# Will this change to a Trainium2 kernel pass its check?

The kernel runs 3 model parts in a row (vith, minicpm2, bitnet) on the 8 cores of one Trainium2 chip. It is written with Tile and Bass and kept as a source tree under src/, which a build step joins into one file. The check builds it, runs it in the instruction-level simulator with the race detector on, and compares the outputs with a reference. The source before the change passes.

## The change

~~~diff
--- a/src/bitnet/plan.py
+++ b/src/bitnet/plan.py
@@ -16,13 +16,13 @@
     Load("b_wu", "bitnet_w_up", "(p k) n -> p k n"),
 ]
 def plan(a):
-    a.buf("b_kn", (P, PAIRS // 4, 4, c.HD), BF16, "v_qkv", "v_ffnB")
+    a.buf("b_kn", (P, PAIRS // 4, 4, c.HD), BF16, "v_qkv", "m_ffnA2")
     a.buf("b_kT", (P, PAIRS, PAST), BF16, "v_out", "b_attn")
     a.buf("b_vn", (PAST, PAIRS, c.HD), BF16, "m_qkvB", "b_attn")
     a.buf("b_wqkv", (P, c.TILES, Q_OWN + 2 * KV_OWN), BF16, "m_qkvA", "b_qkv")
-    a.buf("b_wo", (P, c.TILES, Q_OWN), BF16, "m_ffnB", "b_out")
+    a.buf("b_wo", (P, c.TILES, Q_OWN), BF16, "m_ffnA", "b_out")
     a.buf("b_wg", (P, c.TILES, FF_OWN), BF16, "m_ffnB", "b_ffn")
-    a.buf("b_wu", (P, c.TILES, FF_OWN), BF16, "b_out", "b_ffn", over="v_hidden")
+    a.buf("b_wu", (P, c.TILES, FF_OWN), BF16, "b_attn", "b_ffn")
     a.buf("b_wd", (c.FF_P, CORES, c.FF_TILES, Q_OWN), BF16, "b_attn", "end")
     a.buf("b_rope", (P, P), BF16, "start", "b_attn")
     a.buf("b_gm", (c.T, Q_OWN), BF16, "start", "b_out")
--- a/src/common/down.py
+++ b/src/common/down.py
@@ -7,10 +7,9 @@
 def hidden(k, cfg, g, f):
     last = f == cfg.FF_TILES - 1
     return k.buf(f"{cfg.name}_last{g.name}")[:] if last else k.buf(f"{cfg.name}_hid{g.name}")[:, f, :]
-def partial(k, cfg, g, w, w_tile, part):
-    nc, tokens, hid = k.nc, g.tokens, [hidden(k, cfg, g, f) for f in range(cfg.FF_TILES)]
-    tiles = (*(k.buf(f"{cfg.name}_{n}{g.name}") for n in ("hid", "last")), w_tile, part)
-    for a in range(0, cfg.TILES, PAIR):
+def partial(k, name, moving, w, buffers, part):
+    nc, (rows, tokens), n = k.nc, moving[0].shape, part.shape[2]
+    for a in range(0, n, PAIR):
         bank, acc = k.banks.whole("mm", (P, PAIR, tokens))
         out = part[:, :, a : a + PAIR, :].rearrange("p s m t -> p m s t")
         moved = acc.rearrange("p m (s t) -> p m s t", s=CORES)
@@ -18,14 +17,18 @@
             groups = []
             for m in range(PAIR):
                 cols = slice((a + m) * P, (a + m + 1) * P)
-                groups.append((acc[:, m, :], [(w[: cfg.FF_P, f, cols], hid[f]) for f in range(cfg.FF_TILES)]))
+                groups.append((acc[:, m, :], [(w[:rows, i, cols], x) for i, x in enumerate(moving)]))
             if not a:
                 return accumulate_last(nc, groups)
             return [accumulate(nc, *g) for g in groups][-1]
         def move(on_dve):
             return nc.vector.tensor_copy(out, moved) if on_dve else nc.scalar.copy(out, moved)
-        k.pipeline.step("down", (bank, *tiles), fill, move)
+        k.pipeline.step(name, (bank, *buffers, part), fill, move)
         yield
+def project(k, cfg, g, w, w_tile, part):
+    moving = [hidden(k, cfg, g, f) for f in range(cfg.FF_TILES)]
+    buffers = [k.buf(f"{cfg.name}_{n}{g.name}") for n in ("hid", "last")]
+    yield from partial(k, "down", moving, w, (*buffers, w_tile), part)
 def folded(k, recv):
     tiles, mine = recv.shape[2], recv.shape[3]
     acc = k.bank("ac", (P, tiles, mine))
--- a/src/common/softmax.py
+++ b/src/common/softmax.py
@@ -21,7 +21,7 @@
         k.nc.tensor.transpose(ps[:, b, :], it.p[:, b * P : (b + 1) * P], k.buf("ident")[:])
     it.pT = k.scratch((P, 4, P), BF16, "pT", 2)
     k.copy(it.pT[:, : it.blocks, :], ps)
-def attend(k, cfg, chunks, blocks_of, scores, values, out_of, done):
+def attend(k, cfg, chunks, blocks_of, scores, values, out_of, done=lambda t: None):
     heads = cfg.HEADS
     items = [Item(t, h, blocks_of(t)) for t in chunks for h in range(heads)]
     rows = {t: Rows(k, cfg, out_of(t)) for t in chunks}
--- a/src/minicpm2/attention.py
+++ b/src/minicpm2/attention.py
@@ -1,6 +1,5 @@
 from src.common import softmax
-from src.common.dims import CORES, P
-from src.common.exchange import box, scatter_mix
+from src.common.dims import P
 from src.minicpm2.config import C as c
 def query(k, h):
     rows = slice(c.HD, P) if h == 1 else slice(0, c.HD)
@@ -15,9 +14,5 @@
         nc.tensor.matmul(ps[:, here], lhsT=k.buf("ident")[:], rhs=k.buf("causal")[:], start=False, stop=True)
     def out_of(t):
         return mix[:, t - g.first, :].rearrange("p (h e) -> p h e", h=c.HEADS)
-    def done(t):
-        if t == g.range[-1]:
-            out = box(k, f"{g.name}1", CORES, c.COLS)[: g.mine]
-            scatter_mix(k, out, mix[:])
-    yield from softmax.attend(k, c, g.range, lambda t: t + 1, scores, lambda it, b: k.buf("m_v")[:, b, :], out_of, done)
+    yield from softmax.attend(k, c, g.range, lambda t: t + 1, scores, lambda it, b: k.buf("m_v")[:, b, :], out_of)
 
--- a/src/minicpm2/config.py
+++ b/src/minicpm2/config.py
@@ -3,4 +3,5 @@
 TURNED = 32
 Q, K = C.COLS, C.HD
 IN_TILES = 10
+MIX_P, MIX_TILES = 96, Q // 96
 
--- a/src/minicpm2/ffn.py
+++ b/src/minicpm2/ffn.py
@@ -26,7 +26,7 @@
         yield
 def run(k, g):
     yield from up(k, g)
-    yield from down.partial(k, c, g, k.buf("m_wdown"), k.buf("m_wdown"), k.buf("m_part"))
+    yield from down.project(k, c, g, k.buf("m_wdown"), k.buf("m_wdown"), k.buf("m_part"))
 def send(k, g):
     scatter_tiles(k, arrived(k, g), k.buf("m_part")[:])
 def arrived(k, g):
--- a/src/minicpm2/out_proj.py
+++ b/src/minicpm2/out_proj.py
@@ -1,10 +1,25 @@
-from src.common import norms, residual, vectors
-from src.common.dims import CORES
-from src.common.exchange import box, tiles
+from src.common import down, norms, vectors
+from src.common.dims import BF16, CORES, P
+from src.common.exchange import box, scatter_tiles, tiles
+from src.common.residual import add_scaled
 from src.minicpm2.config import C as c
+from src.minicpm2.config import MIX_P, MIX_TILES
+def turn(k, g):
+    mix, out = k.buf(f"m_mix{g.name}"), k.buf(f"m_mixT{g.name}")
+    ps = k.bank("tr", (MIX_P, MIX_TILES, g.tokens), BF16)
+    for t in range(g.chunks):
+        for i in range(MIX_TILES):
+            k.nc.tensor.transpose(ps[:, i, t * P : (t + 1) * P], mix[:, t, i * MIX_P : (i + 1) * MIX_P], k.buf("ident")[:])
+    k.copy(out[:], ps)
 def project(k, g):
-    mix = box(k, f"{g.name}1", c.D)[: g.mine]
-    yield from residual.project(k, c, mix, [k.buf("m_wo0"), k.buf("m_wo1")], k.buf(f"m_mixT{g.name}"), k.buf(f"m_x{g.name}")[:], k.buf(f"m_x1{g.name}")[:])
+    turn(k, g)
+    yield
+    mixT, w, part = k.buf(f"m_mixT{g.name}"), k.buf("m_wo"), k.buf("m_sum")
+    yield from down.partial(k, "out", [mixT[:, i, :] for i in range(MIX_TILES)], w, (mixT, w), part)
+    scatter_tiles(k, box(k, f"{g.name}1", CORES, c.TILES, g.mine), part[:])
+def finish(k, g):
+    acc = down.folded(k, box(k, f"{g.name}1", CORES, c.TILES, g.mine))
+    add_scaled(k, k.buf(f"m_x1{g.name}")[:], acc, c.Y_SCALE, k.buf(f"m_x{g.name}")[:])
 def normalize(k, g):
     x1, h2 = k.buf(f"m_x1{g.name}")[:], k.buf(f"m_h2{g.name}")[:]
     k.nc.vector.tensor_mul(h2, x1, norms.over_tokens(vectors.cols(k, "minicpm2_g_m"), g.mine))
--- a/src/minicpm2/plan.py
+++ b/src/minicpm2/plan.py
@@ -3,16 +3,17 @@
 from src.common.groups import GROUPS
 from src.common.stream import Load
 from src.minicpm2.config import C as c
-from src.minicpm2.config import K, Q, TURNED
+from src.minicpm2.config import K, MIX_P, MIX_TILES, Q, TURNED
 ALL = ("core_a", "core_b", "hbm")
 SHARDS = {f"minicpm2_{n}": (None, ALL) for n in ("w_q", "w_k", "w_v", "w_gate", "w_up")}
-SHARDS["minicpm2_w_down"] = (ALL, None)
+SHARDS |= {f"minicpm2_{n}": (ALL, None) for n in ("w_o", "w_down")}
 VECTORS = [("minicpm2_g_a", c.TILES, P), ("minicpm2_g_m", c.TILES, P)]
 LOADS = [
     Load("m_wqkv", "minicpm2_w_q", cols=(0, Q)),
     Load("m_wqkv", "minicpm2_w_k", cols=(Q, Q + K)),
     Load("m_wqkv", "minicpm2_w_v", cols=(Q + K, Q + 2 * K)),
 ]
+OUT_LOADS = [Load("m_wo", "minicpm2_w_o", p=MIX_P)]
 DOWN_LOADS = [Load("m_wdown", "minicpm2_w_down", p=c.FF_P)]
 PHASES = {"A": ("v_ffnB", "m_qkvA", "m_qkvB", "m_ffnA", "m_ffnB"), "B": ("m_qkvA", "m_qkvB", "m_ffnA2", "b_attn", "b_out")}
 def plan(a):
@@ -21,9 +22,9 @@
     a.buf("m_perm", (P, P), BF16, "start", "m_qkvB")
     a.buf("m_sign", (P, 3), F32, "start", "v_attn")
     a.buf("m_wqkv", (P, c.TILES, Q + 2 * K), BF16, "v_qkv", "m_qkvB")
-    for half in range(2):
-        a.buf(f"m_wo{half}", (P, c.TILES // 2, c.D), BF16, "v_out", "m_ffnA2")
-    a.buf("m_wgu", (P, 2, c.TILES, c.FF_TILES * c.FF_P), BF16, "m_qkvA", "b_attn", over="v_hidden")
+    a.buf("m_wo", (MIX_P, MIX_TILES, c.D), BF16, "v_qkv", "m_ffnA2")
+    a.buf("m_sum", (P, CORES, c.TILES, GROUPS[0].mine), BF16, "m_qkvB", "m_ffnA2")
+    a.buf("m_wgu", (P, 2, c.TILES, c.FF_TILES * c.FF_P), BF16, "v_out", "b_attn")
     a.buf("m_wdown", (c.FF_P, c.FF_TILES, c.D), BF16, "v_ffnA", "b_out")
     a.buf("m_qA", (P, c.T), BF16, "m_qkvA", "m_qkvB")
     a.buf("m_qB", (c.HD, c.T), BF16, "m_qkvA", "m_qkvB")
@@ -35,16 +36,12 @@
         a.buf(f"m_x{g.name}", (P, c.TILES, n), BF16, arrive, "m_ffnA2")
         a.buf(f"m_h{g.name}", (P, c.TILES, n), BF16, arrive, attn)
         a.buf(f"m_mix{g.name}", (P, g.chunks, c.COLS), BF16, attn, out)
-        a.buf(f"m_mixT{g.name}", (P, c.TILES, n), BF16, out, out)
+        a.buf(f"m_mixT{g.name}", (MIX_P, MIX_TILES, g.tokens), BF16, out, out)
         a.buf(f"m_x1{g.name}", (P, c.TILES, n), F32, out, leave)
         a.buf(f"m_h2{g.name}", (P, c.TILES, n), BF16, out, ffn)
         down.plan(a, c, g, *{"A": ("m_ffnA", "m_ffnA"), "B": ("m_ffnB2", "b_out")}[g.name])
         a.buf(f"m_y{g.name}", (P, c.TILES, n), BF16, leave, "b_ffn")
         a.buf(f"m_rows{g.name}", (n, c.D + (1024 if g is GROUPS[0] else 0)), BF16, leave, "b_ffn")
-def load_out(k, stream, half):
-    tile, n = k.buf(f"m_wo{half}"), c.TILES // 2
-    src = k.ins["minicpm2_w_o"].rearrange("(p k) n -> p k n", p=P)[:, half * n : (half + 1) * n, :]
-    stream.fill(tile, [(tile[:], src)])
 def load_hidden(k, stream):
     tile = k.buf("m_wgu")
     copies = [(tile[:, i], k.ins[n].rearrange("(k p) n -> p k n", p=P)) for i, n in enumerate(("minicpm2_w_gate", "minicpm2_w_up"))]
--- a/src/schedule.py
+++ b/src/schedule.py
@@ -78,33 +78,29 @@
 WINDOWS = [
     900, *[430] * 7,
     *[350] * 3, *[300] * 4,
-    *[350] * 4, *[350] * 5, *[400] * 7,
+    *[400] * 3, *[280] * 4, *[250] * 7,
     500, 400, 400, 400, 700, 700, *[400] * 4, *[400] * 6, 0,
 ]
 def load_later(k, stream):
     issue = lambda loads: lambda: stream.issue(loads)
-    out = lambda half: lambda: m_plan.load_out(k, stream, half)
     hidden, values, down = (lambda f=f: f(k, stream) for f in (m_plan.load_hidden, b_cache.load_values, b_plan.load_down))
-    first, b = (out(0), out(1), hidden, issue(m_plan.DOWN_LOADS)), b_plan.LOADS
+    first, b = (hidden, issue(m_plan.DOWN_LOADS)), b_plan.LOADS
     stream.later(WINDOWS, *first, issue(b[:3]), values, issue(b[3:4]), issue(b[4:5]), issue(b[5:]), down)
 def vith_middle(k, stream):
     b_cache.load_keys(k, stream)
-    stream.issue(m_plan.LOADS)
+    stream.issue(m_plan.LOADS + m_plan.OUT_LOADS)
     load_later(k, stream)
-    run(v_attention.run(k))
+    run(weave(v_attention.run(k), *spread(v_ffn.fold_bias(k), 1)))
     stream.window()
     run(v_out_proj.project(k, A))
     run(weave(v_out_proj.normalize(k, A), *spread(v_out_proj.project(k, B), 1)))
     k.keys = b_cache.turn_keys(k)
-    fill = chain(call(v_ffn.fold_bias, k), limit(k.keys, 5))
-    run(weave(v_out_proj.normalize(k, B), *spread(fill, 1, times=3, count=2)))
-    keep_warm(k, 2)
+    run(weave(v_out_proj.normalize(k, B), *spread(limit(k.keys, 5), 1, times=3, count=2)))
 def vith_to_minicpm2(k, stream):
     scale = m_qkv.scale_weights(k)
     run(weave(v_ffn.run(k, A), *spread(stream.windows(7), 2), *spread(scale, 1, times=6, count=2)))
     first = chain(call(v_handover.finish, k, A), m_norm_in.run(k, A))
     run(weave(v_ffn.run(k, B), (5, first, 2), (6, first, 1), (7, first, 0)))
-    run(k.keys)
     run(weave(m_qkv.heads(k, A), *spread(stream.windows(3), 3)))
     v_handover.finish(k, B)
     second = m_norm_in.run(k, B)
@@ -112,16 +108,20 @@
     loads = stream.windows(4)
     run(weave(m_attention.run(k, A), (1, second, 1), (2, second, 0), *spread(loads, 4)))
 def minicpm2(k, stream):
-    project, norms = m_out_proj.project(k, A), m_out_proj.normalize(k, A)
-    project = weave(project, *spread(stream.windows(4), 1))
-    run(weave(m_qkv.heads(k, B), (2, chain(project, limit(norms, 1)), 0), (3, norms, 1), (4, norms, 0)))
-    ffn = m_ffn.run(k, A)
-    run(weave(m_attention.run(k, B), *spread(ffn, 3), *spread(stream.windows(5), 4)))
+    run(m_out_proj.project(k, A))
+    heads = weave(m_qkv.heads(k, B), *spread(stream.windows(3), 2))
+    run(limit(heads, 4))
+    norms, ffn = m_out_proj.normalize(k, A), m_ffn.run(k, A)
+    m_out_proj.finish(k, A)
+    run(limit(norms, 1), weave(heads, (1, norms, 0)))
+    run(weave(m_attention.run(k, B), *spread(ffn, 3), *spread(stream.windows(4), 5)))
+    run(limit(ffn, 2), m_out_proj.project(k, B))
     run(weave(ffn, *spread(stream.windows(7), 1)))
     m_ffn.send(k, A)
-    run(m_out_proj.project(k, B))
+    m_out_proj.finish(k, B)
     rows = chain(*(v_handover.turn_rows(k, g) for g in (A, B)))
     run(weave(m_out_proj.normalize(k, B), *spread(rows, 1, times=2, count=2)))
+    run(k.keys)
     run(b_norm_in.run(k))
 def minicpm2_to_bitnet(k, stream):
     ffn = m_ffn.run(k, B)
--- a/src/vith/ffn.py
+++ b/src/vith/ffn.py
@@ -12,6 +12,7 @@
     acc = k.bank("st", (P, n))
     for f in range(n):
         accumulate(nc, acc[:, f : f + 1], [(w[:, i, f * P : (f + 1) * P], b[:, i : i + 1]) for i in range(c.TILES)])
+        yield
     nc.vector.tensor_add(k.buf("v_bup")[:], acc, vectors.cols(k, "vith_b_up"))
 def up(k, g):
     nc, h = k.nc, box(k, f"{g.name}0", CORES, c.TILES, g.mine)
@@ -29,6 +30,6 @@
 def run(k, g):
     part = k.buf("v_part")
     yield from up(k, g)
-    yield from down.partial(k, c, g, plan.w_down(k), k.buf("v_hidden"), part)
+    yield from down.project(k, c, g, plan.w_down(k), k.buf("v_hidden"), part)
     scatter_tiles(k, box(k, f"{g.name}1", CORES, c.TILES, g.mine), part[:])
 
~~~

## Review

The diff rewrites the minicpm2 output projection in src/minicpm2/out_proj.py so that partial sums go through down.partial and scatter_tiles into box(f"{g.name}1"). The generator partial itself lies in src/common/down.py. What shapes do partial and folded in that file assume?

~~~text
$ cat -n src/common/down.py | sed -n '1,70p'
1	from src.common.dims import BF16, CORES, P
2	from src.common.matmul import accumulate, accumulate_last, fold
3	PAIR = 2
4	def plan(arena, cfg, g, first, last):
5	    arena.buf(f"{cfg.name}_hid{g.name}", (cfg.FF_P, cfg.FF_TILES - 1, g.tokens), BF16, first, last)
6	    arena.buf(f"{cfg.name}_last{g.name}", (cfg.FF_P, g.tokens), BF16, first, last)
7	def hidden(k, cfg, g, f):
8	    last = f == cfg.FF_TILES - 1
9	    return k.buf(f"{cfg.name}_last{g.name}")[:] if last else k.buf(f"{cfg.name}_hid{g.name}")[:, f, :]
10	def partial(k, cfg, g, w, w_tile, part):
11	    nc, tokens, hid = k.nc, g.tokens, [hidden(k, cfg, g, f) for f in range(cfg.FF_TILES)]
12	    tiles = (*(k.buf(f"{cfg.name}_{n}{g.name}") for n in ("hid", "last")), w_tile, part)
13	    for a in range(0, cfg.TILES, PAIR):
14	        bank, acc = k.banks.whole("mm", (P, PAIR, tokens))
15	        out = part[:, :, a : a + PAIR, :].rearrange("p s m t -> p m s t")
16	        moved = acc.rearrange("p m (s t) -> p m s t", s=CORES)
17	        def fill():
18	            groups = []
19	            for m in range(PAIR):
20	                cols = slice((a + m) * P, (a + m + 1) * P)
21	                groups.append((acc[:, m, :], [(w[: cfg.FF_P, f, cols], hid[f]) for f in range(cfg.FF_TILES)]))
22	            if not a:
23	                return accumulate_last(nc, groups)
24	            return [accumulate(nc, *g) for g in groups][-1]
25	        def move(on_dve):
26	            return nc.vector.tensor_copy(out, moved) if on_dve else nc.scalar.copy(out, moved)
27	        k.pipeline.step("down", (bank, *tiles), fill, move)
28	        yield
29	def folded(k, recv):
30	    tiles, mine = recv.shape[2], recv.shape[3]
31	    acc = k.bank("ac", (P, tiles, mine))
32	    fold(k.nc, acc.rearrange("p m t -> p (m t)"), k.buf("ident")[:], [recv[:, r, :, :].rearrange("p m t -> p (m t)") for r in range(CORES)])
33	    return acc
~~~

The lines show that down.partial splits the token axis of acc by CORES into part, and folded sums CORES rows of recv; boxes and waits are not in this file. The diff sizes m_sum with GROUPS[0].mine for both groups, imported in its plan hunk from src/common/groups.py. Are mine, tokens and chunks equal for A and B?

~~~text
$ cat -n src/common/groups.py | sed -n '1,40p'
1	from dataclasses import dataclass
2	from src.common.dims import CORES, OWN, P
3	@dataclass(frozen=True)
4	class Group:
5	    name: str
6	    first: int
7	    chunks: int
8	    @property
9	    def tokens(self):
10	        return self.chunks * P
11	    @property
12	    def mine(self):
13	        return self.chunks * OWN
14	    @property
15	    def cols(self):
16	        return slice(self.first * P, self.first * P + self.tokens)
17	    @property
18	    def range(self):
19	        return range(self.first, self.first + self.chunks)
20	A, B = Group("A", 0, 2), Group("B", 2, 2)
21	GROUPS = (A, B)
22	def group_of(t):
23	    return next(g for g in GROUPS if t in g.range)
24	def in_order(gathered, i, g):
25	    return gathered[:, :, i, :].rearrange("p r (t j) -> p t r j", t=g.chunks)
26	def by_owner(gathered, i):
27	    return gathered[:, :, i, :]
28	assert CORES * OWN == P
~~~

Both groups have 2 chunks, so mine is 2*OWN in each and the m_sum shape fits both. in_order (line 25) regroups owner-major columns r,(t j) as t,r,j, while the new turn writes mixT chunk by chunk. The diff replaces scatter_mix by scatter_tiles, both from src/common/exchange.py: which tokens does each send to which core?

~~~text
$ cat -n src/common/exchange.py | sed -n '1,80p'
1	from dataclasses import dataclass
2	from src.common.dims import BF16, F32, P, WORLD
3	BOXES = {
4	    "A0": (P, 3072),
5	    "A1": (P, 3840),
6	    "B0": (P, 3072),
7	    "B1": (P, 3072),
8	    "X": (P, 320),
9	}
10	SCALES = {"A": 0, "B": 32}
11	FLOATS = {"scales": (64, 256), "sums": (8, 96)}
12	def plan(arena, first, last):
13	    for name, (p, cols) in BOXES.items():
14	        arena.buf(f"box_{name}", (p, cols), BF16, first, last)
15	    for name, shape in FLOATS.items():
16	        arena.buf(f"box_{name}", shape, F32, first, last)
17	@dataclass
18	class Move:
19	    out: object
20	    src: object
21	    how: dict
22	def gather(out, src, pattern):
23	    return Move(out, src, dict(repeat=pattern))
24	def scatter(out, src, pattern):
25	    return Move(out, src, dict(rearrange=pattern))
26	class Wire:
27	    def __init__(self, k, stack, sends, dram):
28	        self.dram = {name: k.nc.dram_tensor(name, list(shape), BF16) for name, shape in dram.items()}
29	        boxes = [k.buf(f"box_{name}")[:] for name in (*BOXES, *FLOATS)]
30	        whole = [t[tuple(slice(None) for _ in t.shape)] for t in self.dram.values()]
31	        self.cc = stack.enter_context(k.tc.collective(replica_groups=WORLD, shared_outs=[*boxes, *whole], sems=sends))
32	        self.sems = list(self.cc.sems)
33	    def take(self):
34	        return self.sems.pop(0)
35	    def begin(self, *moves):
36	        return self._add((self.take(), 0, []), moves)
37	    def finish(self, begun, *moves):
38	        sem, total, outs = self._add(begun, moves)
39	        self.cc.wait_inc(sem, total, acquire=outs)
40	    def send(self, *moves):
41	        self.finish(self.begin(*moves))
42	    def _add(self, begun, moves):
43	        sem, total, outs = begun
44	        for m in moves:
45	            total += self.cc.remote_dma_broadcast_einops(m.out, m.src, remote_sem=sem, **m.how)
46	        return sem, total, [*outs, *(m.out for m in moves)]
47	    @property
48	    def sent(self):
49	        return self.cc.last_trigger
50	def box(k, name, *dims):
51	    n, letters = 1, "abcd"[: len(dims)]
52	    for d in dims:
53	        n *= d
54	    v = k.buf(f"box_{name}")[:, :n]
55	    if len(dims) == 1:
56	        return v
57	    sizes = dict(zip(letters[:-1], dims))
58	    return v.rearrange(f"p ({' '.join(letters)}) -> p {' '.join(letters)}", **sizes)
59	def tiles(out, src):
60	    flat = src.rearrange("p m t -> p (m t)")
61	    return gather(out.rearrange("p r m t -> p r (m t)"), flat, "R p f -> S p R f")
62	def scale_row(k, group, n):
63	    at = SCALES[group]
64	    return k.buf("box_scales")[at : at + 1, : n * 8].rearrange("p (r m) -> p r m", m=n)
65	def scales(k, group, row):
66	    return gather(scale_row(k, group, row.shape[1]), row, "R p n -> S p R n")
67	def sums(k, row):
68	    return gather(k.buf("box_sums")[:], row, "R p n -> S (R p) n")
69	def scatter_tiles(k, out, src):
70	    flat = lambda t: t.rearrange("p r m t -> p r (m t)")
71	    k.wire.send(scatter(flat(out), flat(src), "R p S f -> S p R f"))
72	def scatter_mix(k, out, src):
73	    k.wire.send(scatter(out, src, "R (S j) t n -> S (t j) R n"))
~~~

scatter_mix takes rows (S j) of each chunk t, so core S gets OWN rows of every chunk; scatter_tiles sends the S-th run of columns that partial cut. With mixT written chunk by chunk in turn, S=0 would hold 2*OWN rows of the first chunk: open, wrong tokens. Also open: box reuse, semaphore supply, memory, PSUM banks, stream windows. Where are in_order, by_owner, box and sends used?

~~~text
$ grep -rnE 'in_order|by_owner|box\(k|sends|wire\.(begin|finish|send)|scatter_tiles|chunk_order|def bank|MIX_|CORES, WORLD|OWN =' src
src/minicpm2/norm_in.py:8:    begun = k.wire.begin(tiles(box(k, f"{g.name}0", CORES, n, g.mine), x))
src/minicpm2/attention.py:20:            out = box(k, f"{g.name}1", CORES, c.COLS)[: g.mine]
src/minicpm2/ffn.py:3:from src.common.exchange import box, scatter_tiles
src/minicpm2/ffn.py:4:from src.common.groups import by_owner
src/minicpm2/ffn.py:8:    nc, h, w = k.nc, box(k, f"{g.name}0", CORES, c.TILES, g.mine), k.buf("m_wgu")
src/minicpm2/ffn.py:13:        accumulate(nc, gate, [(w[:, 0, m, cols], by_owner(h, m)) for m in range(c.TILES)])
src/minicpm2/ffn.py:24:        accumulate(nc, rise, [(w[:, 1, m, cols], by_owner(h, m)) for m in range(c.TILES)])
src/minicpm2/ffn.py:31:    scatter_tiles(k, arrived(k, g), k.buf("m_part")[:])
src/minicpm2/ffn.py:33:    return box(k, "A1", CORES, c.TILES, g.mine)
src/minicpm2/out_proj.py:6:    mix = box(k, f"{g.name}1", c.D)[: g.mine]
src/minicpm2/out_proj.py:11:    begun = k.wire.begin(tiles(box(k, f"{g.name}0", CORES, c.TILES, g.mine), h2))
src/minicpm2/qkv.py:4:from src.common.groups import in_order
src/minicpm2/qkv.py:16:    return in_order(box(k, f"{g.name}0", CORES, n, g.mine), m % n, g)
src/schedule.py:132:    b_norm_in.in_order(k)
src/common/groups.py:24:def in_order(gathered, i, g):
src/common/groups.py:26:def by_owner(gathered, i):
src/common/groups.py:28:assert CORES * OWN == P
src/common/dims.py:11:OWN = 16
src/common/exchange.py:27:    def __init__(self, k, stack, sends, dram):
src/common/exchange.py:31:        self.cc = stack.enter_context(k.tc.collective(replica_groups=WORLD, shared_outs=[*boxes, *whole], sems=sends))
src/common/exchange.py:50:def box(k, name, *dims):
src/common/exchange.py:69:def scatter_tiles(k, out, src):
src/common/exchange.py:71:    k.wire.send(scatter(flat(out), flat(src), "R p S f -> S p R f"))
src/common/exchange.py:73:    k.wire.send(scatter(out, src, "R (S j) t n -> S (t j) R n"))
src/common/norms.py:33:    k.wire.finish(begun, scales(k, group, turn(k, r)))
src/common/kernel.py:10:    def bank(self, ring, shape, dtype=F32):
src/vith/handover.py:9:    acc = down.folded(k, box(k, f"{g.name}1", CORES, c.TILES, g.mine))
src/vith/attention.py:22:    out = box(k, f"{g.name}1", CORES, c.COLS)[: g.mine]
src/vith/ffn.py:3:from src.common.exchange import box, scatter_tiles
src/vith/ffn.py:4:from src.common.groups import by_owner
src/vith/ffn.py:17:    nc, h = k.nc, box(k, f"{g.name}0", CORES, c.TILES, g.mine)
src/vith/ffn.py:22:        accumulate(nc, acc, [(w_up[:, i, cols], by_owner(h, i)) for i in range(c.TILES)])
src/vith/ffn.py:33:    scatter_tiles(k, box(k, f"{g.name}1", CORES, c.TILES, g.mine), part[:])
src/vith/out_proj.py:6:    mix = box(k, f"{g.name}1", c.D)[: g.mine]
src/vith/out_proj.py:12:    begun = k.wire.begin(tiles(box(k, f"{g.name}0", CORES, c.TILES, g.mine), h2))
src/bitnet/config.py:10:Q_OWN, KV_OWN = C.D // CORES, KV * C.HD // CORES
src/bitnet/config.py:11:FF_OWN = 3456 // CORES
src/bitnet/norm_in.py:15:    begun = k.wire.begin(tiles(box(k, "A0", CORES, n, OWN), h))
src/bitnet/norm_in.py:21:    k.wire.finish(begun, scales(k, "A", norms.turn(k, r)))
src/bitnet/norm_in.py:25:    k.wire.send(scatter(box(k, "X", Q_OWN), rows, "R j (S n) -> S (R j) n"))
(54 lines in all)
~~~

src/minicpm2/ffn.py:13 and 24 feed h, box 0 from line 8, through by_owner, so FFN columns are owner-major; src/minicpm2/qkv.py:16 uses in_order, which likely leaves queries and mix chunk by chunk. That points to wrong tokens but leaves memory, semaphore order and windows open. The diff also reorders minicpm2 in src/schedule.py. What phases, windows and sends does the old file set?

~~~text
$ cat -n src/schedule.py | sed -n '26,105p'
26	from src.vith import attention as v_attention
27	from src.vith import ffn as v_ffn
28	from src.vith import handover as v_handover
29	from src.vith import norm_in as v_norm_in
30	from src.vith import out_proj as v_out_proj
31	from src.vith import plan as v_plan
32	from src.vith import qkv as v_qkv
33	from src.vith.config import C as V
34	PHASES = [
35	    "start", "v_qkv", "v_attn", "v_out", "v_ffnA", "v_ffnB",
36	    "m_qkvA", "m_qkvB", "m_ffnA", "m_ffnA2", "m_ffnB", "m_ffnB2", "b_qkv", "b_attn", "b_out", "b_ffn", "end",
37	]
38	DRAM = {"y0": (V.T, V.D), "y1": (M.T, M.D)}
39	SENDS = 25
40	def program(k, stack):
41	    stream, k.pipeline = Stream(k), Pipeline(k)
42	    vith_start(k, stream)
43	    k.wire = Wire(k, stack, SENDS, DRAM)
44	    vith_middle(k, stream)
45	    vith_to_minicpm2(k, stream)
46	    minicpm2(k, stream)
47	    minicpm2_to_bitnet(k, stream)
48	    bitnet(k, stream)
49	def vith_start(k, stream):
50	    pid = k.nc.gpsimd.partition_id()
51	    v_norm_in.load(k)
52	    v_norm_in.load_gains(k)
53	    stream.issue(v_plan.QKV_LOADS)
54	    v_norm_in.load_bias(k)
55	    vectors.load(k)
56	    m_rope.load(k)
57	    b_rope.load(k)
58	    b_out_proj.load_gain(k)
59	    stream.issue(v_plan.LOADS)
60	    v_plan.load_hidden(k, stream)
61	    consts.make(k)
62	    v_norm_in.load_own_rows(k, pid)
63	    stats = [v_norm_in.statistics(k, t) for t in A.range]
64	    for t, (low, r) in zip(A.range, stats):
65	        v_norm_in.apply(k, t, low, r)
66	    stats = [v_norm_in.statistics(k, t) for t in B.range[:1]]
67	    keep_warm(k, 12)
68	    v_norm_in.prepare(k)
69	    run(v_norm_in.turn(k, A, 1))
70	    stats += [v_norm_in.statistics(k, t) for t in B.range[1:]]
71	    for t, (low, r) in zip(B.range, stats):
72	        v_norm_in.apply(k, t, low, r)
73	    vectors.turn(k)
74	    v_qkv.prepare(k)
75	    run(weave(v_qkv.run(k, A), *spread(v_norm_in.turn(k, B, 0), 3, count=3)))
76	    small = chain(*(call(v_norm_in.turn_own_rows, k, g) for g in (A, B)), m_rope.make(k), call(b_rope.make, k))
77	    run(weave(v_qkv.run(k, B), *spread(small, 2)))
78	WINDOWS = [
79	    900, *[430] * 7,
80	    *[350] * 3, *[300] * 4,
81	    *[350] * 4, *[350] * 5, *[400] * 7,
82	    500, 400, 400, 400, 700, 700, *[400] * 4, *[400] * 6, 0,
83	]
84	def load_later(k, stream):
85	    issue = lambda loads: lambda: stream.issue(loads)
86	    out = lambda half: lambda: m_plan.load_out(k, stream, half)
87	    hidden, values, down = (lambda f=f: f(k, stream) for f in (m_plan.load_hidden, b_cache.load_values, b_plan.load_down))
88	    first, b = (out(0), out(1), hidden, issue(m_plan.DOWN_LOADS)), b_plan.LOADS
89	    stream.later(WINDOWS, *first, issue(b[:3]), values, issue(b[3:4]), issue(b[4:5]), issue(b[5:]), down)
90	def vith_middle(k, stream):
91	    b_cache.load_keys(k, stream)
92	    stream.issue(m_plan.LOADS)
93	    load_later(k, stream)
94	    run(v_attention.run(k))
95	    stream.window()
96	    run(v_out_proj.project(k, A))
97	    run(weave(v_out_proj.normalize(k, A), *spread(v_out_proj.project(k, B), 1)))
98	    k.keys = b_cache.turn_keys(k)
99	    fill = chain(call(v_ffn.fold_bias, k), limit(k.keys, 5))
100	    run(weave(v_out_proj.normalize(k, B), *spread(fill, 1, times=3, count=2)))
101	    keep_warm(k, 2)
102	def vith_to_minicpm2(k, stream):
103	    scale = m_qkv.scale_weights(k)
104	    run(weave(v_ffn.run(k, A), *spread(stream.windows(7), 2), *spread(scale, 1, times=6, count=2)))
105	    first = chain(call(v_handover.finish, k, A), m_norm_in.run(k, A))
~~~

The hazard list stands: token order, memory placement, semaphore supply, PSUM banks, window count. Through a.buf the diff changes the live phases of b_kn, b_wo, b_wu and m_wgu, puts m_wo in place of m_wo0 and m_wo1, and adds m_sum. Where is the arena that places these tiles, and what capacity and phase rules does it apply?

~~~text
$ grep -rnE 'def buf|class Arena|PHASES|over=|CAPACITY|LIMIT|sbuf|class Banks|def whole|RINGS|banks\.|SENDS|raise |assert ' src
src/main.py:13:    arena = Arena(schedule.PHASES)
src/main.py:14:    consts.plan(arena, schedule.PHASES[0], schedule.PHASES[-1])
src/main.py:15:    vectors.plan(arena, schedule.PHASES[0], schedule.PHASES[-1])
src/main.py:17:    exchange.plan(arena, schedule.PHASES[0], schedule.PHASES[-1])
src/minicpm2/plan.py:17:PHASES = {"A": ("v_ffnB", "m_qkvA", "m_qkvB", "m_ffnA", "m_ffnB"), "B": ("m_qkvA", "m_qkvB", "m_ffnA2", "b_attn", "b_out")}
src/minicpm2/plan.py:26:    a.buf("m_wgu", (P, 2, c.TILES, c.FF_TILES * c.FF_P), BF16, "m_qkvA", "b_attn", over="v_hidden")
src/minicpm2/plan.py:34:        n, (arrive, attn, out, ffn, leave) = g.mine, PHASES[g.name]
src/schedule.py:34:PHASES = [
src/schedule.py:39:SENDS = 25
src/schedule.py:43:    k.wire = Wire(k, stack, SENDS, DRAM)
src/common/down.py:14:        bank, acc = k.banks.whole("mm", (P, PAIR, tokens))
src/common/arena.py:4:LIMIT = 184 * 1024
src/common/arena.py:36:class Arena:
src/common/arena.py:40:    def buf(self, name, shape, dtype, first, last, over=""):
src/common/arena.py:41:        assert name not in self.buffers and shape[0] <= P, name
src/common/arena.py:45:            assert max(base.last, base.held) < b.first and b.bytes <= base.bytes, name
src/common/arena.py:56:            if peak <= LIMIT:
src/common/arena.py:59:        assert self.peak <= LIMIT, f"SBUF plan needs {self.peak} bytes"
src/common/groups.py:28:assert CORES * OWN == P
src/common/banks.py:3:RINGS = {
src/common/banks.py:10:assert sum(RINGS.values()) == 8
src/common/banks.py:11:class Banks:
src/common/banks.py:15:            for name, n in RINGS.items()
src/common/banks.py:19:    def whole(self, ring, shape, dtype=F32):
src/common/banks.py:24:        assert cols <= wide, shape
src/common/vectors.py:10:    assert at <= P, at
src/common/vectors.py:27:    assert i < n
src/common/kernel.py:8:    def buf(self, name):
src/common/kernel.py:11:        return self.banks.take(ring, shape, dtype)
src/build.py:87:            assert isinstance(n.ctx, ast.Load) and n.lineno == n.end_lineno, f"{at}: not supported"
src/bitnet/plan.py:25:    a.buf("b_wu", (P, c.TILES, FF_OWN), BF16, "b_out", "b_ffn", over="v_hidden")
~~~

The grep points to src/common/arena.py, with LIMIT at line 4, buf at line 40 and three asserts; src/schedule.py:39 supplies 25 sends. The diff lets m_wgu and b_wu be placed freely instead of over v_hidden. How does the arena choose offsets, and does it try several orders?

~~~text
$ cat -n src/common/arena.py | sed -n '1,80p'
1	import random
2	from dataclasses import dataclass
3	from src.common.dims import P, size
4	LIMIT = 184 * 1024
5	GRAIN = 64
6	ORDERS = 600
7	@dataclass
8	class Buffer:
9	    name: str
10	    shape: tuple
11	    dtype: object
12	    first: int
13	    last: int
14	    over: str = ""
15	    offset: int = -1
16	    held: int = -1
17	    @property
18	    def bytes(self):
19	        n = size(self.dtype)
20	        for d in self.shape[1:]:
21	            n *= d
22	        return -(-n // GRAIN) * GRAIN
23	    def meets(self, other):
24	        return self.first <= max(other.last, other.held) and other.first <= max(self.last, self.held)
25	def fit(order):
26	    done, offsets = [], {}
27	    for b in order:
28	        at = 0
29	        for o in sorted((o for o in done if o.meets(b)), key=lambda o: offsets[o.name]):
30	            if offsets[o.name] - at >= b.bytes:
31	                break
32	            at = max(at, offsets[o.name] + o.bytes)
33	        offsets[b.name] = at
34	        done.append(b)
35	    return offsets
36	class Arena:
37	    def __init__(self, stages):
38	        self.at = {s: i for i, s in enumerate(stages)}
39	        self.buffers, self.tiles, self.pool = {}, {}, None
40	    def buf(self, name, shape, dtype, first, last, over=""):
41	        assert name not in self.buffers and shape[0] <= P, name
42	        b = self.buffers[name] = Buffer(name, tuple(shape), dtype, self.at[first], self.at[last], over)
43	        if over:
44	            base = self.buffers[over]
45	            assert max(base.last, base.held) < b.first and b.bytes <= base.bytes, name
46	            base.held = b.last
47	    def solve(self):
48	        rng, best = random.Random(1), None
49	        for n in range(ORDERS):
50	            noise = {b.name: 1 + (0.6 * rng.random() if n else 0) for b in self.buffers.values()}
51	            order = sorted((b for b in self.buffers.values() if not b.over), key=lambda b: (-b.bytes * noise[b.name], b.first, b.name))
52	            offsets = fit(order)
53	            peak = max(offsets[b.name] + b.bytes for b in order)
54	            if best is None or peak < best[0]:
55	                best = (peak, offsets)
56	            if peak <= LIMIT:
57	                break
58	        self.peak = best[0]
59	        assert self.peak <= LIMIT, f"SBUF plan needs {self.peak} bytes"
60	        for b in self.buffers.values():
61	            b.offset = best[1][b.over or b.name]
62	    def open(self, pool):
63	        self.pool = pool
64	    def tile(self, name):
65	        if name not in self.tiles:
66	            b = self.buffers[name]
67	            self.tiles[name] = self.pool.tile(list(b.shape), b.dtype, name=name, tag=name, offset=b.offset)
68	        return self.tiles[name]
~~~

The schedule lines read so far place the v_ and m_ stages but show no tile order. The diff lists new a.buf lines in src/minicpm2/plan.py and src/bitnet/plan.py beside unchanged ones. What shape and phases do the a.buf and arena.buf lines give?

~~~text
$ grep -rnE '(a|arena)\.buf\(' src
src/minicpm2/plan.py:19:    a.buf("m_cs_rows", (P, 2, CHUNKS, TURNED), BF16, "start", "v_attn")
src/minicpm2/plan.py:20:    a.buf("m_cs", (P, 2, 2, c.T), BF16, "start", "m_qkvB")
src/minicpm2/plan.py:21:    a.buf("m_perm", (P, P), BF16, "start", "m_qkvB")
src/minicpm2/plan.py:22:    a.buf("m_sign", (P, 3), F32, "start", "v_attn")
src/minicpm2/plan.py:23:    a.buf("m_wqkv", (P, c.TILES, Q + 2 * K), BF16, "v_qkv", "m_qkvB")
src/minicpm2/plan.py:25:        a.buf(f"m_wo{half}", (P, c.TILES // 2, c.D), BF16, "v_out", "m_ffnA2")
src/minicpm2/plan.py:26:    a.buf("m_wgu", (P, 2, c.TILES, c.FF_TILES * c.FF_P), BF16, "m_qkvA", "b_attn", over="v_hidden")
src/minicpm2/plan.py:27:    a.buf("m_wdown", (c.FF_P, c.FF_TILES, c.D), BF16, "v_ffnA", "b_out")
src/minicpm2/plan.py:28:    a.buf("m_qA", (P, c.T), BF16, "m_qkvA", "m_qkvB")
src/minicpm2/plan.py:29:    a.buf("m_qB", (c.HD, c.T), BF16, "m_qkvA", "m_qkvB")
src/minicpm2/plan.py:30:    a.buf("m_kk", (P, c.T), BF16, "m_qkvA", "m_qkvB")
src/minicpm2/plan.py:31:    a.buf("m_v", (P, CHUNKS, c.HD), BF16, "m_qkvA", "m_qkvB")
src/minicpm2/plan.py:32:    a.buf("m_part", (P, CORES, c.TILES, GROUPS[0].mine), BF16, "m_ffnA", "b_out")
src/minicpm2/plan.py:35:        a.buf(f"m_x{g.name}", (P, c.TILES, n), BF16, arrive, "m_ffnA2")
src/minicpm2/plan.py:36:        a.buf(f"m_h{g.name}", (P, c.TILES, n), BF16, arrive, attn)
src/minicpm2/plan.py:37:        a.buf(f"m_mix{g.name}", (P, g.chunks, c.COLS), BF16, attn, out)
src/minicpm2/plan.py:38:        a.buf(f"m_mixT{g.name}", (P, c.TILES, n), BF16, out, out)
src/minicpm2/plan.py:39:        a.buf(f"m_x1{g.name}", (P, c.TILES, n), F32, out, leave)
src/minicpm2/plan.py:40:        a.buf(f"m_h2{g.name}", (P, c.TILES, n), BF16, out, ffn)
src/minicpm2/plan.py:42:        a.buf(f"m_y{g.name}", (P, c.TILES, n), BF16, leave, "b_ffn")
src/minicpm2/plan.py:43:        a.buf(f"m_rows{g.name}", (n, c.D + (1024 if g is GROUPS[0] else 0)), BF16, leave, "b_ffn")
src/common/down.py:5:    arena.buf(f"{cfg.name}_hid{g.name}", (cfg.FF_P, cfg.FF_TILES - 1, g.tokens), BF16, first, last)
src/common/down.py:6:    arena.buf(f"{cfg.name}_last{g.name}", (cfg.FF_P, g.tokens), BF16, first, last)
src/common/consts.py:5:    arena.buf("ident", (P, P), BF16, first, last)
src/common/consts.py:6:    arena.buf("ident32", (P, P), F32, first, last)
src/common/consts.py:7:    arena.buf("ones", (P, P), BF16, first, last)
src/common/consts.py:8:    arena.buf("ones32", (P, P), F32, first, last)
src/common/consts.py:9:    arena.buf("power", (P, P), F32, first, last)
src/common/consts.py:10:    arena.buf("warm", (P, 512), BF16, first, last)
src/common/consts.py:11:    arena.buf("causal", (P, P), BF16, first, last)
src/common/vectors.py:12:    arena.buf("vec_rows", (P, P), BF16, first, first)
src/common/vectors.py:13:    arena.buf("vec", (P, P), F32, first, last)
src/common/exchange.py:14:        arena.buf(f"box_{name}", (p, cols), BF16, first, last)
src/common/exchange.py:16:        arena.buf(f"box_{name}", shape, F32, first, last)
src/vith/plan.py:28:    a.buf("v_x", (P, CHUNKS, c.D), BF16, "start", "v_qkv")
src/vith/plan.py:29:    a.buf("v_h", (P, CHUNKS, c.D), BF16, "start", "v_qkv")
src/vith/plan.py:30:    a.buf("v_hT", (P, c.TILES, c.T), BF16, "start", "v_qkv")
src/vith/plan.py:31:    a.buf("v_gb", (P, 2, c.TILES), BF16, "start", "v_qkv")
src/vith/plan.py:32:    a.buf("v_gb32", (P, 2, c.TILES), F32, "start", "v_qkv")
src/vith/plan.py:33:    a.buf("v_bq", (P, c.HEADS), F32, "start", "v_qkv")
(83 lines in all)
~~~

Lines 23-34 of src/common/arena.py place tiles whose phases meet on separate bytes, and line 59 asserts a peak of at most 184*1024 bytes; the full peak was not shown. The diff changes WINDOWS and windows() calls; the Stream behind them lies in src/common. How does it open windows and issue loads, and on which queue?

~~~text
$ grep -rnE '.*' src/common/stream.py
1:from dataclasses import dataclass
2:from src.common.dims import P, size
3:RING = 8
4:FULL = (RING, 512 * 1024)
5:WINDOW = (6, 160 * 1024)
6:@dataclass
7:class Load:
8:    buf: str
9:    src: str
10:    layout: str = "(k p) n -> p k n"
11:    p: int = P
12:    cols: tuple = ()
13:class Stream:
14:    def __init__(self, k):
15:        self.k, self.n, self.at = k, 0, 0
16:        self.depth, self.piece = FULL
17:        self.sems = [k.tc.alloc_semaphore(f"stream{i}") for i in range(RING)]
18:        self.gate, self.open = k.tc.alloc_semaphore("gate"), 0
19:        self.todo, self.sizes, self.left = [], None, 0
20:    def later(self, kbs, *loads):
21:        self.depth, self.piece = WINDOW
22:        self.todo, self.sizes, self.next = list(loads), [kb * 1024 for kb in kbs], 0
23:        self.left = self.sizes[0]
24:    def window(self, n=1):
25:        for _ in range(n):
26:            with self.k.tc.tile_critical(name=f"window{self.open}", done={}):
27:                self.k.nc.tensor.nop().then_inc(self.gate, 1)
28:            self.open += 1
29:        while self.todo and self.next < self.open:
30:            self.todo.pop(0)()
31:    def windows(self, times):
32:        for _ in range(times):
33:            self.window()
34:            yield
35:    def fill(self, tile, copies):
36:        pieces = [(self._window_of(d), d, s) for dst, src in copies for d, s in split(dst, src, self.piece)]
37:        sync, self.n, opened = self.k.nc.sync, self.n + 1, 0
38:        sems = [self.sems[(self.at + i) % self.depth] for i in range(min(self.depth, len(pieces)))]
39:        self.at += len(pieces)
40:        done = {(s, 16 * len(range(j, len(pieces), self.depth))): [tile[:]] for j, s in enumerate(sems)}
(84 lines in all)
~~~

The diff reshapes the old minicpm2 function, where heads, attention and the out projection are woven. What does the old stage order do with projections, norms and windows?

~~~text
$ cat -n src/schedule.py | sed -n '102,155p'
102	def vith_to_minicpm2(k, stream):
103	    scale = m_qkv.scale_weights(k)
104	    run(weave(v_ffn.run(k, A), *spread(stream.windows(7), 2), *spread(scale, 1, times=6, count=2)))
105	    first = chain(call(v_handover.finish, k, A), m_norm_in.run(k, A))
106	    run(weave(v_ffn.run(k, B), (5, first, 2), (6, first, 1), (7, first, 0)))
107	    run(k.keys)
108	    run(weave(m_qkv.heads(k, A), *spread(stream.windows(3), 3)))
109	    v_handover.finish(k, B)
110	    second = m_norm_in.run(k, B)
111	    run(limit(second, 1))
112	    loads = stream.windows(4)
113	    run(weave(m_attention.run(k, A), (1, second, 1), (2, second, 0), *spread(loads, 4)))
114	def minicpm2(k, stream):
115	    project, norms = m_out_proj.project(k, A), m_out_proj.normalize(k, A)
116	    project = weave(project, *spread(stream.windows(4), 1))
117	    run(weave(m_qkv.heads(k, B), (2, chain(project, limit(norms, 1)), 0), (3, norms, 1), (4, norms, 0)))
118	    ffn = m_ffn.run(k, A)
119	    run(weave(m_attention.run(k, B), *spread(ffn, 3), *spread(stream.windows(5), 4)))
120	    run(weave(ffn, *spread(stream.windows(7), 1)))
121	    m_ffn.send(k, A)
122	    run(m_out_proj.project(k, B))
123	    rows = chain(*(v_handover.turn_rows(k, g) for g in (A, B)))
124	    run(weave(m_out_proj.normalize(k, B), *spread(rows, 1, times=2, count=2)))
125	    run(b_norm_in.run(k))
126	def minicpm2_to_bitnet(k, stream):
127	    ffn = m_ffn.run(k, B)
128	    run(m_handover.turn_rows(k, A))
129	    b_norm_in.send_rows(k)
130	    v_handover.send_rows(k)
131	    run(b_qkv.scale_weights(k), limit(ffn, 1), stream.windows(1))
132	    b_norm_in.in_order(k)
133	    b_qkv.run(k)
134	    b_qkv.send(k)
135	    run(weave(limit(ffn, 3), *spread(stream.windows(3), 1)))
136	    b_attention.turn_heads(k)
137	    gpsimd_behind(k, k.buf("b_cols")[:, 0, :])
138	    m_handover.send_rows(k, A)
139	    run(weave(b_attention.attend(k), *spread(stream.windows(2), 1)))
140	    b_attention.send(k)
141	    v_handover.store(k)
142	    m_handover.store(k, A)
143	    run(weave(limit(ffn, 4), *spread(stream.windows(4), 1)))
144	    b_out_proj.project(k)
145	    b_out_proj.send(k)
146	    run(weave(ffn, *spread(stream.windows(6), 1)))
147	    m_ffn.send(k, B)
148	def bitnet(k, stream):
149	    b_out_proj.turn(k)
150	    run(stream.windows(1))
151	    b_out_proj.inverse_rms(k)
152	    b_ffn.up(k)
153	    b_ffn.send(k)
154	    m_handover.finish(k, B)
155	    run(m_handover.turn_rows(k, B))
~~~

Lines 24-30 of src/common/stream.py open a window by an increment of gate on the tensor queue and then issue waiting loads while next is below open; the schedule lines show B's projection before its norms. Bytes and banks remain open. The diff makes the step name an argument of partial: the FFN still passes "down", the output projection passes "out". How does the pipeline treat a step name and its tiles?

~~~text
$ grep -rnE 'def |"down"|"out"|"up"|self\.|wait|return|whole|RINGS|: [0-9]' src/common/pipeline.py
3:    def __init__(self, k):
4:        self.k, self.n = k, 0
5:        self.made = [k.tc.alloc_semaphore(f"made{i}") for i in range(RING)]
6:        self.moved = [k.tc.alloc_semaphore(f"moved{i}") for i in range(RING)]
7:    def step(self, name, tiles, fill, move):
8:        nc, turn = self.k.nc, self.n % RING
9:        made, moved, on_dve = self.made[turn], self.moved[turn], self.n % 2
10:        self.n += 1
11:        with self.k.tc.tile_critical(name=f"{name}{self.n}", done={(made, 1): [], (moved, 1): [t[:] for t in tiles]}):
13:            (nc.vector if on_dve else nc.scalar).wait_ge(made, 1)
~~~

The token order question is decided by how queries reach the attention chunks. The grep pointed to src/minicpm2/qkv.py:16, which calls in_order on box 0, and the diff hunk for src/minicpm2/attention.py indexes mix by t - g.first. Do the head columns end up chunk by chunk in m_qA, m_qB, m_kk and m_v?

~~~text
$ cat -n src/minicpm2/qkv.py | sed -n '1,75p'
1	from src.common import norms, vectors
2	from src.common.dims import BF16, CORES, P
3	from src.common.exchange import box
4	from src.common.groups import in_order
5	from src.common.matmul import accumulate, accumulate_by
6	from src.minicpm2 import rope
7	from src.minicpm2.config import IN_TILES as n
8	from src.minicpm2.config import C as c
9	from src.minicpm2.config import K, Q
10	def scale_weights(k):
11	    w, gain = k.buf("m_wqkv"), vectors.cols(k, "minicpm2_g_a")
12	    for m in range(c.TILES):
13	        k.nc.vector.tensor_scalar_mul(w[:, m, :], w[:, m, :], gain[:, m : m + 1])
14	        yield
15	def rows_in(k, g, m):
16	    return in_order(box(k, f"{g.name}0", CORES, n, g.mine), m % n, g)
17	def heads(k, g):
18	    nc, w, kk = k.nc, k.buf("m_wqkv"), k.buf("m_kk")
19	    acc = k.bank("mm", (P, 2, g.tokens))
20	    for i in (1, 0):
21	        accumulate(nc, acc[:, i, :], [(w[:, m, i * P : (i + 1) * P], rows_in(k, g, m)) for m in range(c.TILES)])
22	        if i:
23	            r = norms.rows_of(k, g, ordered=True)
24	        yield
25	    raw = k.scratch((P, 2, g.tokens), BF16, "pT", 2)
26	    nc.vector.tensor_mul(raw[:], acc, norms.over_tiles(r, 2))
27	    yield from values(k, g, r)
28	    lo, hi, every = slice(0, c.HD), slice(c.HD, P), slice(0, P)
29	    outs = [(1, hi, kk[hi, g.cols]), (1, lo, k.buf("m_qB")[:, g.cols]), (0, every, k.buf("m_qA")[:, g.cols])]
30	    yield from rope.turn(k, raw[:], g, outs)
31	    nc.scalar.copy(kk[lo, g.cols], kk[hi, g.cols])
32	def values(k, g, r):
33	    nc, w = k.nc, k.buf("m_wqkv")
34	    acc = k.bank("mm", (c.HD, g.tokens))
35	    yield from accumulate_by(nc, acc, [(w[:, m, Q + K :], rows_in(k, g, m)) for m in range(c.TILES)], c.TILES // 2)
36	    cols = k.scratch((c.HD, g.tokens), BF16, "pT", 2)
37	    nc.vector.tensor_mul(cols[:], acc, r[: c.HD, :])
38	    ps = k.bank("tr", (P, g.chunks, c.HD), BF16)
39	    for t in range(g.chunks):
40	        nc.tensor.transpose(ps[:, t, :], cols[:, t * P : (t + 1) * P], k.buf("ident")[: c.HD, : c.HD])
41	    nc.scalar.copy(k.buf("m_v")[:, g.first : g.first + g.chunks, :], ps)
~~~

The answer on order is yes: src/minicpm2/qkv.py:16 takes the columns through in_order, and lines 29, 38-41 write them by g.cols and by chunk t. The grep on the step name shows it used in the tile_critical name, while the semaphores come from self.n. The SBUF peak, SHARDS row load and PSUM banks remain open. Does the check report wrong values?

## Verdict

1. The change replaces scatter_mix plus a full-weight projection by turn, down.partial and scatter_tiles.
2. Before, src/common/exchange.py:73 split the rows of every chunk as (S j) and sent them to core S as rows (t j): OWN=16 rows of each of two chunks.
3. Queries and values are chunk-ordered (src/minicpm2/qkv.py:16, 29, 38-41 and src/common/groups.py:25). The diff's turn writes chunk t to columns t*P to (t+1)*P and does not regroup them.
4. src/common/down.py:16 splits columns as (s t), which expects owner-major order; src/minicpm2/ffn.py:13 and 24 supply that through by_owner. With mine = 2*16 = 32, core 0 now gets tokens 0-31 of the first chunk, where it owns 0-15 of both chunks. finish adds the sums of tokens 16-31 to m_x of tokens 0-15 of the second chunk. This hazard fires.
5. The step name forms a tile_critical name; the semaphores follow self.n (src/common/pipeline.py:8-11). That part is closed.
6. Sends per group: one scatter_mix becomes one scatter_tiles, so this part of the supply in src/schedule.py:39 is unchanged.
7. Open: the SBUF peak against src/common/arena.py:59, tile reuse by early loads, the stream gates beyond src/common/stream.py:40, PSUM banks and reuse of the A1 box. No line read makes any of them fire, and they weigh less than step 4.

Forecast: wrong values.

## The check

~~~text
tile_stack_vith_minicpm2_bitnet.py: 49 modules, 1749 lines
Relative error of output 0 in the simulator: 3.502e-03
Relative error of output 1 in the simulator: 8.248e-02
Relative error of output 2 in the simulator: 1.427e-01
E   AssertionError: relative error 8.247948e-02 > 2e-2 in output 1
E   assert 0.08247947729269671 < 0.02
1 failed
~~~

## Finding the cause

The check reports wrong values: output 0 is at 3.502e-03, output 1 at 8.248e-02 and output 2 at 1.427e-01. The columns of mixT must be regrouped by owner before down.partial cuts them. turn ends in k.copy of ps, and bank lives in src/common/kernel.py. What operands does k.copy accept, and on which engine does it run?

~~~text
$ cat -n src/common/kernel.py | sed -n '1,50p'
1	from src.common.dims import BANK_F32, F32, P
2	class Kernel:
3	    def __init__(self, tc, ins, outs, arena, banks, small):
4	        self.tc, self.nc, self.outs = tc, tc.nc, outs
5	        self.ins = {name: t[:] for name, t in ins.items()}
6	        self.arena, self.banks, self.small = arena, banks, small
7	        self.turn = 0
8	    def buf(self, name):
9	        return self.arena.tile(name)
10	    def bank(self, ring, shape, dtype=F32):
11	        return self.banks.take(ring, shape, dtype)
12	    def scratch(self, shape, dtype, tag, bufs):
13	        return self.small.tile(list(shape), dtype, name=tag, tag=tag, bufs=bufs)
14	    def copy(self, out, in_):
15	        self.turn ^= 1
16	        if self.turn:
17	            self.nc.vector.tensor_copy(out, in_)
18	        else:
19	            self.nc.scalar.copy(out, in_)
~~~

The columns now sit chunk by chunk in mixT and the patch needs an owner-major view of them. The earlier diff hunk sets Load("m_wo", ..., p=MIX_P) and SHARDS for w_o. How are the shards of a weight assigned to cores?

~~~text
$ grep -rnE 'SHARDS|ALL = |core_a|core_b' src
src/main.py:11:    return {**v_plan.SHARDS, **m_plan.SHARDS, **b_plan.SHARDS}
src/minicpm2/plan.py:7:ALL = ("core_a", "core_b", "hbm")
src/minicpm2/plan.py:8:SHARDS = {f"minicpm2_{n}": (None, ALL) for n in ("w_q", "w_k", "w_v", "w_gate", "w_up")}
src/minicpm2/plan.py:9:SHARDS |= {f"minicpm2_{n}": (ALL, None) for n in ("w_o", "w_down")}
src/vith/plan.py:6:ALL = ("core_a", "core_b", "hbm")
src/vith/plan.py:7:SHARDS = {f"vith_{n}": (None, ALL) for n in ("w_q", "w_k", "w_v", "w_up")}
src/vith/plan.py:8:SHARDS |= {f"vith_{n}": (ALL,) for n in ("b_q", "b_k", "b_v", "b_up")}
src/vith/plan.py:9:SHARDS["vith_w_down"] = (ALL, None)
src/bitnet/plan.py:5:ALL = ("core_a", "core_b", "hbm")
src/bitnet/plan.py:6:SHARDS = {f"bitnet_{n}": (None, ALL) for n in ("w_q", "w_k", "w_v", "w_o", "w_gate", "w_up", "w_down")}
src/bitnet/plan.py:7:SHARDS |= {f"bitnet_{n}": (ALL, None, None, None) for n in ("k_past", "v_past")}
src/bitnet/plan.py:8:SHARDS["bitnet_g_m"] = (ALL,)
~~~

The row order of m_wo must also match the columns that turn cuts at i*MIX_P. src/common/stream.py:10 gives the default layout "(k p) n -> p k n". Where is Y_SCALE defined and used, and how does add_scaled combine the folded sums with m_x?

~~~text
$ grep -rnE 'Y_SCALE|def add_scaled|add_scaled\(|scalar_tensor_tensor' src
src/minicpm2/handover.py:7:    add_scaled(k, k.buf(f"m_y{g.name}")[:], acc, c.Y_SCALE, k.buf(f"m_x1{g.name}")[:])
src/minicpm2/config.py:2:C = Layer("minicpm2", T=512, D=1536, HEADS=3, HD=64, FF_P=120, FF_TILES=4, EPS=1e-6, SCALE=0.125, Y_SCALE=0.194)
src/minicpm2/ffn.py:16:            nc.vector.scalar_tensor_tensor(both[:], r, 0.5, r, ALU.mult, ALU.mult)
src/minicpm2/ffn.py:22:        nc.vector.scalar_tensor_tensor(s, t, 1.0, s, ALU.add, ALU.mult)
src/minicpm2/out_proj.py:22:    add_scaled(k, k.buf(f"m_x1{g.name}")[:], acc, c.Y_SCALE, k.buf(f"m_x{g.name}")[:])
src/common/layer.py:13:    Y_SCALE: float = 1.0
src/common/norms.py:42:    nc.vector.scalar_tensor_tensor(c[:], over_tiles(sums, n), -1.0 / (n * P), x, ALU.mult, ALU.add)
src/common/residual.py:16:    add_scaled(k, out, acc, cfg.Y_SCALE, x)
src/common/residual.py:17:def add_scaled(k, out, y, scale, x):
src/common/residual.py:21:        k.nc.vector.scalar_tensor_tensor(out, y, scale, x, ALU.mult, ALU.add)
src/vith/handover.py:10:    add_scaled(k, y[:, :n, :], acc, c.Y_SCALE, x1[:])
src/vith/handover.py:12:    add_scaled(k, y[:, n:, :], acc[:, :again, :], c.Y_SCALE, x1[:, :again, :])
src/vith/qkv.py:15:    nc.vector.scalar_tensor_tensor(k.buf(out)[:, :, g.cols], acc, scale, spread, ALU.mult, ALU.add)
src/bitnet/norm_in.py:14:    add_scaled(k, h, acc[:, :, :OWN], M.Y_SCALE, x1[:, :, :OWN])
src/bitnet/norm_in.py:17:    add_scaled(k, k.buf("m_yA")[:], acc, M.Y_SCALE, x1)
src/bitnet/ffn.py:24:        nc.vector.scalar_tensor_tensor(a[:n, f, :], gate[:n, f, :], 0.0, r, ALU.max, ALU.mult)
~~~

The diff builds MIX_TILES = Q // 96 in src/minicpm2/config.py from C.COLS. Which values do D, HEADS and HD have there, so that the column views can be written for the right number of tiles?

~~~text
$ cat -n src/minicpm2/config.py | sed -n '1,9p'
1	from src.common.layer import Layer
2	C = Layer("minicpm2", T=512, D=1536, HEADS=3, HD=64, FF_P=120, FF_TILES=4, EPS=1e-6, SCALE=0.125, Y_SCALE=0.194)
3	TURNED = 32
4	Q, K = C.COLS, C.HD
5	IN_TILES = 10
6	MIX_P, MIX_TILES = 96, Q // 96
~~~

src/common/kernel.py:14-19 shows that k.copy passes its two operands on unchanged and alternates between vector and scalar, so a regrouping view can be tried in the copy. config.py:2 gives D=1536 and HEADS*HD=192, so MIX_TILES is 2. The shard lines give w_o rows to each core but do not show its heads. Does a copy for each chunk into owner-major columns remove the error?

The check names output 1, relative error 8.248e-02 against the 2e-2 limit. turn in src/minicpm2/out_proj.py, which the change added, transposes chunk t of the mix into columns t*P to (t+1)*P and copies them to mixT unchanged. down.partial then cuts those columns as (s t) with s=CORES, and scatter_tiles (src/common/exchange.py:69-71) sends run s to core s. Each run has 2*16=32 columns, so core 0 gets the sums of rows 0-31 of the first chunk, while the replaced scatter_mix (line 73) gave it rows 0-15 of each chunk, the tokens of its residual. finish adds the sums to m_x of those own tokens, so on core 0 the sums of rows 16-31 join rows 0-15 of the second chunk. The line that set it off is k.copy(out[:], ps) in turn.

~~~diff
--- a/src/minicpm2/out_proj.py
+++ b/src/minicpm2/out_proj.py
@@ -10,7 +10,9 @@
     for t in range(g.chunks):
         for i in range(MIX_TILES):
             k.nc.tensor.transpose(ps[:, i, t * P : (t + 1) * P], mix[:, t, i * MIX_P : (i + 1) * MIX_P], k.buf("ident")[:])
-    k.copy(out[:], ps)
+    owned = out[:].rearrange("p i (r t j) -> p i r t j", r=CORES, t=g.chunks)
+    for t in range(g.chunks):
+        k.copy(owned[:, :, :, t, :], ps[:, :, t * P : (t + 1) * P].rearrange("p i (r j) -> p i r j", r=CORES))
 def project(k, g):
     turn(k, g)
     yield
~~~

The check likely passes. Output 0 likely stays near 3.5e-03, and outputs 1 and 2 likely fall below 2e-2, because the sums then reach the cores that own their tokens. The remaining risk is that another row order in m_wo is wrong too, which would leave output 1 above the limit.

~~~text
tile_stack_vith_minicpm2_bitnet.py: 49 modules, 1751 lines
Relative error of output 0 in the simulator: 3.502e-03
Relative error of output 1 in the simulator: 3.964e-03
Relative error of output 2 in the simulator: 6.576e-03
1 passed
~~~

## Why

In the changed src/minicpm2/out_proj.py, turn copied chunk t of the mix into columns t*P to (t+1)*P of mixT. down.partial splits those columns as (s t) with s=CORES, so scatter_tiles sent core 0 the sums of tokens 0-31 of the group's first chunk, while its m_x holds tokens 0-15 of each of the two chunks. There finish added the sums of tokens 16-31 to tokens 0-15 of the second chunk. The changed kernel gave 8.248e-02 in output 1; with only the copy in turn regrouped by owner, output 1 fell to 3.964e-03, output 2 from 1.427e-01 to 6.576e-03, and the check passed.

In these runs, columns ordered chunk by chunk failed where partial cut them into one run per core, and owner-major columns, as by_owner supplies for the FFN, held.

Read before the verdict: src/common/down.py:1-70, src/common/groups.py:1-40, src/common/exchange.py:1-80, src/schedule.py:26-105, src/common/arena.py:1-80, src/schedule.py:102-155, src/minicpm2/qkv.py:1-75.
